# Will this change to a Trainium2 kernel pass its check?

The kernel runs 4 model parts in a row (aimv2, gmlpb, mamba370, rnnt) on the 8 cores of one Trainium2 chip. It is written with Tile and Bass and kept as a source tree under src/, which a build step joins into one file. The check builds it, runs it in the instruction-level simulator with the race detector on, and compares the outputs with a reference. The source before the change passes.

## The change

~~~diff
--- a/src/aimv2/down.py
+++ b/src/aimv2/down.py
@@ -13,16 +13,16 @@
     c = k.dve(k.nc.vector.tensor_tensor(k["y0_0"][:, cols], bank[0:ABC, :], k["x1_0"][:, cols], ALU.add))
     finished(k, "y0_0", (k.dve, c))
     return c
-def rest_sums(k, bank):
+def rest_sums(k, bank, lo, hi):
     nc = k.nc
-    for f in range(TILES):
+    for f in range(lo, hi):
         for n in range(2):
             k.stream.ready(nc.tensor, f"down{n}{f // 8}")
             last = nc.tensor.matmul(bank[D * n:D * n + D, :], k["hid"][:, f, ABC:ABC + D], k[f"down{n}{f // 8}"][:, f % 8, :], start=f == 0, stop=f == TILES - 1)
-    c = k.pe(last)
-    for n in range(2):
-        for j in range(3):
-            k.stream.release(f"down{n}{j}", k.pe, c)
+        if f == hi - 1:
+            k.pe(last)
+        if f % 2:
+            yield
 def rest_out(k, bank):
     k.pe.hold(k.nc.vector)
     finished(k, "y0_1", (k.dve, k.dve(k.nc.vector.tensor_tensor(k["y0_1"][:], bank[:], k["x1_1"][:], ALU.add))))
--- a/src/mamba370/sequence.py
+++ b/src/mamba370/sequence.py
@@ -1,5 +1,5 @@
 from src.aimv2.down import first_out, rest_sums
-from src.common.pe import warm
+from src.common.pe import Feed, warm
 from src.common.section import behind, finished, section
 from src.mamba370 import link
 from src.mamba370.mix import Mix
@@ -35,6 +35,7 @@
         p.conv(0)
         got, copied = link.links(k, [(k.dve, p.u[3]), (k.act, mix.rows), *p.evac.values()], [k.bank[1], k.bank[2], k.bank[0]])
         p.conv(1)
+        finished(k, "pre", (k.pe, k.pe.n))
         k.dve.hold(nc.tensor, mix.columns)
         p.gate(0, k.bank[7])
         mix.spread(2)
@@ -52,6 +53,7 @@
         mix.fade(3)
         p.gate(1, k.bank[2])
         k.stream.release("wf", k.pe, k.pe.n)
+        k.stream.issue("mwo11")
         mix.join(2)
         first = mix.finish(0, nc.gpsimd, k.pool)
         mix.product(2, vd)
@@ -63,5 +65,5 @@
         finished(k, "send5_0", (k.pool, first))
         finished(k, "send5_1", (k.dve, end))
         behind(k)
-        rest_sums(k, k.bank[0])
+        Feed(rest_sums(k, k.bank[0], 0, 8)).drain()
 
--- a/src/rnnt/last.py
+++ b/src/rnnt/last.py
@@ -1,4 +1,4 @@
-from src.aimv2.down import rest_out
+from src.aimv2.down import rest_out, rest_sums
 from src.common.dims import LN_EXP, SIGMOID
 from src.common.pe import Feed, warm
 from src.common.section import behind, finished, section
@@ -11,11 +11,8 @@
     with section(k, "last"):
         nc.scalar.preload_act_table_set(LN_EXP)
         gained, squared = own.gains_out(k)
-        rest_out(k, k.bank[0])
         k.dve.hold(nc.gpsimd, gained[1])
         padded = k.pool(nc.gpsimd.memset(k["trC"][:], 0.0))
-        k.dve.hold(nc.sync, gained[1])
-        k.stream.issue("mwo11")
         first = Feed(own.w_out(k, 0, gained, lambda: k.act.hold(nc.vector, scale), k.bank[2]))
         first.take(4)
         scale = own.sums(k, squared[1], k.bank[1])
@@ -27,7 +24,7 @@
         k.stream.issue("rup0")
         k.stream.issue("rdn0")
         half = []
-        rest = Feed(own.w_out(k, 1, gained, lambda: None, k.bank[1]))
+        rest = Feed(own.w_out(k, 1, gained, lambda: None, k.bank[1]), rest_sums(k, k.bank[0], 8, 22))
         def between(i):
             if rest.take(2) < 2:
                 k.stream.issue("rdn1")
@@ -37,6 +34,8 @@
         def after(i):
             if i == 7:
                 statistics(k, 0, half[0])
+            if i == 8:
+                rest_out(k, k.bank[0])
         end = loop(k, ready, between, after)
         nc.scalar.preload_act_table_set(LN_EXP)
         end = mlp(k, end)
~~~

## Review

The change drops the releases of down{n}{j} in src/aimv2/down.py, moves the issue of mwo11 from src/rnnt/last.py to src/mamba370/sequence.py, and splits rest_sums over two sections. From those names in the diff: where are mwo11, the down tiles, hid, x1_1 and the stream's issue, ready and release named across src?

~~~text
$ grep -rnE 'mwo11|down\{|down[01][0-2]|"hid"|x1_1|y0_1|"pre"|class Stream|def (issue|ready|release|finished|section|behind)\b' src
src/aimv2/down.py:7:        k.stream.ready(nc.tensor, f"down{n}{f // 8}")
src/aimv2/down.py:8:        last = nc.tensor.matmul(bank[0:ABC, :], k["hid"][:, f, 0:ABC], k[f"down{n}{f // 8}"][:, f % 8, :], start=f == 0, stop=f == TILES - 1)
src/aimv2/down.py:20:            k.stream.ready(nc.tensor, f"down{n}{f // 8}")
src/aimv2/down.py:21:            last = nc.tensor.matmul(bank[D * n:D * n + D, :], k["hid"][:, f, ABC:ABC + D], k[f"down{n}{f // 8}"][:, f % 8, :], start=f == 0, stop=f == TILES - 1)
src/aimv2/down.py:25:            k.stream.release(f"down{n}{j}", k.pe, c)
src/aimv2/down.py:28:    finished(k, "y0_1", (k.dve, k.dve(k.nc.vector.tensor_tensor(k["y0_1"][:], bank[:], k["x1_1"][:], ALU.add))))
src/aimv2/project.py:7:    x0, x1 = k["x1_0"], k["x1_1"]
src/aimv2/project.py:25:    x0, x1, h0, h1 = k["x1_0"], k["x1_1"], k["h2_0"], k["h2_1"]
src/aimv2/plan.py:31:    "x1_1": (W + 4096, [128, 512], F32),
src/aimv2/plan.py:36:    "y0_1": (W + 14400, [128, 512], BF16),
src/aimv2/plan.py:38:    "hid": (W + 32768, [128, 22, OWN], BF16),
src/aimv2/dense.py:12:ISSUE = {1: "down01", 2: "win1", 3: "win0", 5: "wout1"}
src/aimv2/dense.py:27:        def behind(g):
src/aimv2/loads.py:14:DOWN = [[(f"down{n}{j}", [128, 8, 512], _down(n, j, cnt)) for j, cnt in enumerate((8, 8, 6))] for n in range(2)]
src/aimv2/gate_up.py:11:    h2T, hid = k["h2T"], k["hid"]
src/schedule.py:41:    rest, = outputs.gather(k, ("y0_rest", k["y0_1"][:]))
src/common/section.py:3:def section(k, name):
src/common/section.py:18:def finished(k, names, *at):
src/common/section.py:21:def behind(k):
src/common/stream.py:4:class Stream:
src/common/stream.py:25:    def issue(self, upto):
src/common/stream.py:34:    def ready(self, engine, *names):
src/common/stream.py:38:    def release(self, name, lane, count, last=True):
src/gmlpb/dense_out.py:20:        k.stream.issue("down12")
src/gmlpb/spatial.py:20:                    k.stream.issue("down10")
src/mamba370/project.py:6:    k.pool(nc.gpsimd.memset(k["pre"][:, :, 0:4], 0.0))
src/mamba370/project.py:27:        n = lane(copy(k["pre"][:, f, 4:516], bank[:]))
src/mamba370/project.py:35:            last = nc.tensor.matmul(bank[:], k["dtap"][:, 4 * f + j, :], k["pre"][:, f, 1 + j:513 + j], start=j == 0, stop=j == 3)
src/mamba370/plan.py:13:    "pre": (W + 24544, [128, 4, 516], BF16),
src/rnnt/last.py:18:        k.stream.issue("mwo11")
~~~

The grep placed the stream's issue, ready and release at src/common/stream.py lines 25, 34 and 38, and a release by name is dropped for down{n}{j}. From line 4 of that file: how does the stream pick a slot for a tile, what does issue wait for, and what happens if a tile is never released?

~~~text
$ cat -n src/common/stream.py | sed -n '1,60p'
1	from src.common.arena import RING, SLOT, SLOTS
2	from src.common.lanes import Lane
3	from src.common.section import finished
4	class Stream:
5	    def __init__(self, k, loads, slots):
6	        self.k, self.loads, self.next = k, loads, 0
7	        self.lane = [Lane(k.tc, f"slot{s}") for s in range(SLOTS)]
8	        self.slot = {load[0]: s for load, s in zip(loads, slots, strict=True)}
9	        self.holder, self.freed = {}, set()
10	        self.credit, self.arrival = {}, {}
11	        k.lanes += self.lane
12	        k.loose |= set(self.lane)
13	    def restart(self):
14	        self.credit, self.arrival = {}, {}
15	    def take(self, engine):
16	        name, shape, _ = self.loads[self.next]
17	        s = self.slot[name]
18	        old = self.holder.get(s)
19	        assert old is None or old in self.freed, f"{name} would overwrite {old}, which is still in use"
20	        for lane, count in self.credit.pop(s, ()):
21	            lane.hold(engine, count)
22	        self.holder[s] = name
23	        self.next += 1
24	        return self.k.place(name, RING + SLOT * s, shape)
25	    def issue(self, upto):
26	        k = self.k
27	        while upto not in self.holder.values() or self.holder[self.slot[upto]] != upto:
28	            name, _, parts = self.loads[self.next]
29	            t, lane = self.take(k.nc.sync), self.lane[self.slot[name]]
30	            for where, src in parts(k):
31	                lane.dma(k.nc.sync.dma_start(out=t[where], in_=src))
32	            self.arrival[name] = lane.n
33	            finished(k, name, (lane, lane.n))
34	    def ready(self, engine, *names):
35	        for name in names:
36	            if name in self.arrival:
37	                self.lane[self.slot[name]].hold(engine, self.arrival[name])
38	    def release(self, name, lane, count, last=True):
39	        s = self.slot[name]
40	        arrived = [(self.lane[s], self.arrival[name])] if name in self.arrival else []
41	        finished(self.k, name, *arrived, (lane, count))
42	        if last:
43	            self.credit[s] = ((lane, count),)
44	            self.freed.add(name)
~~~

The stream refuses a load by an assertion at line 19 of src/common/stream.py when the slot's old holder is not in freed, and restart at line 13 empties credit and arrival. From loads, slots, restart, issue and RING named there: which slot does each load take, and where are restart and each issue called?

~~~text
$ grep -rnE 'Stream\(|restart\(|\.issue\(|\.release\(|RING|SLOTS?\b|LOADS|DOWN\b|MWO|mwo' src
src/main.py:25:    k.stream = Stream(k, schedule.LOADS, schedule.SLOT)
src/aimv2/down.py:25:            k.stream.release(f"down{n}{j}", k.pe, c)
src/aimv2/project.py:21:        k.stream.release(f"wo{j}", pe, c)
src/aimv2/dense.py:19:        k.stream.issue("wpg")
src/aimv2/dense.py:31:                k.stream.issue(ISSUE[g])
src/aimv2/attention.py:28:        k.stream.issue("up4")
src/aimv2/loads.py:14:DOWN = [[(f"down{n}{j}", [128, 8, 512], _down(n, j, cnt)) for j, cnt in enumerate((8, 8, 6))] for n in range(2)]
src/aimv2/gate_up.py:29:                        k.stream.release(name, pe, c)
src/schedule.py:13:LOADS = [*gmlpb_loads.POSITION, *aimv2_loads.FIRST, *mamba_loads.W_IN, *aimv2_loads.DOWN[0], *gmlpb_loads.W_IN, *gmlpb_loads.W_OUT,
src/schedule.py:14:         *aimv2_loads.DOWN[1], *mamba_loads.W_OUT[0], *rnnt_loads.GATES, *mamba_loads.W_OUT[1], *rnnt_loads.DENSE]
src/schedule.py:15:SLOT = [*range(14), 1,
src/common/section.py:5:        lane.restart()
src/common/section.py:6:    k.stream.restart()
src/common/arena.py:8:RING = 86 * KB
src/common/arena.py:9:SLOT = 8 * KB
src/common/arena.py:10:SLOTS = 14
src/common/arena.py:11:EXTRA = RING + SLOT * SLOTS
src/common/stream.py:1:from src.common.arena import RING, SLOT, SLOTS
src/common/stream.py:7:        self.lane = [Lane(k.tc, f"slot{s}") for s in range(SLOTS)]
src/common/stream.py:13:    def restart(self):
src/common/stream.py:24:        return self.k.place(name, RING + SLOT * s, shape)
src/common/lanes.py:4:    def restart(self):
src/gmlpb/dense_in.py:69:        k.stream.release(f"win{j}", pe, pe.n)
src/gmlpb/dense_out.py:20:        k.stream.issue("down12")
src/gmlpb/dense_out.py:24:            k.stream.release(f"wout{h}", pe, c)
src/gmlpb/position.py:12:            k.stream.release(name, k.pool, c)
src/gmlpb/spatial.py:20:                    k.stream.issue("down10")
src/mamba370/sequence.py:18:        k.stream.issue("rback0")
src/mamba370/sequence.py:24:        k.stream.issue("mwo10")
src/mamba370/sequence.py:54:        k.stream.release("wf", k.pe, k.pe.n)
src/mamba370/own.py:39:            k.stream.ready(nc.tensor, f"mwo{n}0", f"mwo{n}1")
src/mamba370/own.py:41:        last = nc.tensor.matmul(bank[0:AB, :], k["mg"][:, q // 8, q % 8, :], k[f"mwo{n}{tile // 8}"][:, tile % 8, :], start=q == 0, stop=q == 15)
src/mamba370/own.py:45:                k.stream.release(f"mwo{n}{h}", pe, c)
src/mamba370/weights.py:19:    k.stream.release(name, dve, dve(last), last=part > 0)
src/mamba370/loads.py:12:W_OUT = [[(f"mwo{n}{h}", [128, 8, 512], _out(n, h)) for h in range(2)] for n in range(2)]
src/rnnt/drive.py:28:        k.stream.release(f"rin{h}", pe, c)
src/rnnt/last.py:18:        k.stream.issue("mwo11")
src/rnnt/last.py:27:        k.stream.issue("rup0")
src/rnnt/last.py:28:        k.stream.issue("rdn0")
src/rnnt/last.py:33:                k.stream.issue("rdn1")
(42 lines in all)
~~~

Line 25 of src/main.py passes schedule.LOADS and schedule.SLOT, whose start is at lines 13 and 15 of src/schedule.py, and restart is called at src/common/section.py line 6. From those two names: which slots do the six down tiles, the mwo tiles and the rnnt loads share, and in what order do the sections run?

~~~text
$ cat -n src/schedule.py | sed -n '1,60p'
1	from src.aimv2 import loads as aimv2_loads
2	from src.aimv2.attention import attention
3	from src.aimv2.dense import dense
4	from src.common import exchange, outputs
5	from src.common.dims import AB, ABC
6	from src.gmlpb import loads as gmlpb_loads
7	from src.gmlpb.dense_out import dense_out
8	from src.gmlpb.spatial import spatial
9	from src.mamba370 import loads as mamba_loads
10	from src.mamba370.sequence import sequence
11	from src.rnnt.last import last
12	from src.rnnt import loads as rnnt_loads
13	LOADS = [*gmlpb_loads.POSITION, *aimv2_loads.FIRST, *mamba_loads.W_IN, *aimv2_loads.DOWN[0], *gmlpb_loads.W_IN, *gmlpb_loads.W_OUT,
14	         *aimv2_loads.DOWN[1], *mamba_loads.W_OUT[0], *rnnt_loads.GATES, *mamba_loads.W_OUT[1], *rnnt_loads.DENSE]
15	SLOT = [*range(14), 1,
16	        0, 2, 3,
17	        4, 5, 6,
18	        7, 8, 9, 10, 11,
19	        12, 13, 1,
20	        0, 2,
21	        7, 8, 9, 10,
22	        11, 3,
23	        7, 8, 0, 2, 11]
24	def run(k):
25	    outs = k.outs
26	    attention(k)
27	    turn = "R e S t -> S e R t"
28	    exchange.send(k, (k["recv1a"][:], k["send1a"][:], turn), (k["recv1b"][:], k["send1b"][:], turn))
29	    dense(k)
30	    exchange.send(k, (k["recv2"][:], k["gvn"][:].rearrange("p (s f) -> p s f", s=8), "R t S f -> S t R f"))
31	    spatial(k)
32	    exchange.send(k, *[(k[f"recv3_{q}"][:], k[f"send3_{q}"][:], "R f S t -> S f R t") for q in range(2)])
33	    dense_out(k)
34	    exchange.send(k, (k["recv4"][:], k["send4"][:], "R p q l -> S p R q l"))
35	    sequence(k)
36	    exchange.send(k, *[(k[f"recv5_{f}"][:], k[f"send5_{f}"][:], "R p S l -> S p R l") for f in range(2)])
37	    last(k)
38	    arrived = k.nc.gpsimd.tensor_copy(k["ghalf"][0:1, 0:1], k["sq"][0:1, 0, 0, 0:1])
39	    with k.tc.issue_after(arrived.ins):
40	        y1, first = outputs.gather(k, ("y1_all", k["y1"][:]), ("y0_first", k["y0_0"][:]))
41	    rest, = outputs.gather(k, ("y0_rest", k["y0_1"][:]))
42	    outputs.store(k, outs[1], y1, ABC)
43	    y2, = outputs.gather(k, ("y2_all", k["y2"][:]))
44	    outputs.store(k, outs[0], first, ABC)
45	    outputs.store_last(k, outs[0], rest)
46	    outputs.store(k, outs[2], y2, AB)
47	    outputs.store_halves(k, outs[3], outputs.gather_halves(k, k["y3"]))
~~~

The grep for restart put its caller at src/common/section.py lines 5 and 6, and the diff itself adds a call of finished on pre and keeps behind before rest_sums. From those names: what do section, finished and behind do to the lanes, to tiles and to waits across a section's end?

~~~text
$ cat -n src/common/section.py | sed -n '1,40p'
1	from contextlib import contextmanager
2	@contextmanager
3	def section(k, name):
4	    for lane in k.lanes:
5	        lane.restart()
6	    k.stream.restart()
7	    k.used, k.early, done = {}, {}, {}
8	    with k.tc.tile_critical(name=name, done=done):
9	        yield
10	        ends = [(lane, lane.n) for lane in k.lanes if lane.n and lane not in k.loose]
11	        for tensor_name, tensor in k.used.items():
12	            for lane, count in k.early.get(tensor_name, ends):
13	                done.setdefault((lane.sem, count), []).append(tensor[:])
14	        for lane in k.lanes:
15	            if lane.n:
16	                done.setdefault((lane.sem, lane.n), [])
17	    k.used = None
18	def finished(k, names, *at):
19	    for n in [names] if isinstance(names, str) else names:
20	        k.early[n] = at
21	def behind(k):
22	    t = k["scrap"]
23	    k.dve(k.nc.vector.memset(t[0:1, 0:1], 0.0))
24	    k.act(k.nc.scalar.copy(t[32:33, 0:1], k["eps"][32:33, :]))
25	    if k.pool.n:
26	        k.pool.hold(k.nc.gpsimd)
27	        k.pool(k.nc.gpsimd.memset(t[64:65, 0:1], 0.0))
~~~

Lines 15-23 of src/schedule.py list slots 7, 8, 0, 2 and 11 last; early finishes in src/common/section.py replace the section-end waits at line 12. Open hazards: mwo11's slot 3, pre's early end, bank 0 staying open, hid and x1_1 living longer, rest_out before all sums. The diff calls loop with between and after: when does each run in src/rnnt/loop.py, and on which banks?

~~~text
$ cat -n src/rnnt/loop.py | sed -n '1,80p'
1	from src.common.dims import A, ACT, ALU, BF16, SEQ, STEPS
2	from src.common.pe import mm
3	R, N, Z, TURN = 4, 5, 2, 6
4	BACK = ((R, 1), (N, 0), (Z, 2))
5	DRIVE = ((R, 0, 0, 0), (N, 64, 0, 128), (Z, 0, 1, 0))
6	def turn(k, slot, src, ready):
7	    nc, pe, dve = k.nc, k.pe, k.dve
8	    dve.hold(nc.tensor, ready)
9	    pt = k.bank[TURN][:].bitcast(BF16)
10	    pe.hold(nc.vector, pe(nc.tensor.transpose(pt[:, 0:128], src, k["ident"][:])))
11	    c = dve(nc.vector.tensor_copy(k["trT"][:, slot, :], pt[:, 0:128]))
12	    if slot:
13	        view = pt[:, 0:128].rearrange("p (g b) -> p g b", g=4)[:, :, 0:SEQ]
14	        dve(nc.vector.tensor_copy(k["trC"][:, :, SEQ * (slot - 1):SEQ * slot], view))
15	    return c
16	def drive_part(k, i, free):
17	    for (bank, row, gate, lo), (lane, c) in zip(DRIVE, free):
18	        lane.hold(k.nc.tensor, c)
19	        for g in range(4):
20	            mm(k, k.bank[bank][32 * g:32 * g + 32, lo:lo + 128], k["sel"][row:row + A, i, :], k["drive"][row:row + A, gate, 128 * g:128 * g + 128], True)
21	def loop(k, ready, between, after):
22	    nc, pe, act, dve = k.nc, k.pe, k.act, k.dve
23	    state = [k["state0"], k["state1"]]
24	    hb, rg, zg, ng, rn, rn2, zh, omz, nt = (k[n] for n in ("hb", "rg", "zg", "ng", "rn", "rn2", "zh", "omz", "nt"))
25	    first = dve(nc.vector.tensor_copy(state[0][:], k["h0"][:]))
26	    flipped = turn(k, 0, k["h0"][:], first)
27	    for lane, c in ready:
28	        lane.hold(nc.tensor, c)
29	    k.stream.ready(nc.tensor, "rback0", "rback1")
30	    drive_part(k, 0, [(dve, 0)] * 3)
31	    for i in range(STEPS):
32	        old, new = state[i % 2], state[1 - i % 2]
33	        dve.hold(nc.tensor, flipped)
34	        done = {}
35	        for bank, gate in BACK:
36	            for kt in range(4):
37	                for g in range(4):
38	                    w = k[f"rback{kt // 2}"][:, kt % 2, gate, 128 * g:128 * g + 128]
39	                    last = mm(k, k.bank[bank][32 * g:32 * g + 32, 0:128], k["trT"][:, i, 32 * kt:32 * kt + 32], w, False, kt == 3)
40	            done[bank] = pe(last)
41	        pe.hold(nc.scalar, done[R])
42	        r_read = act(nc.scalar.activation(rg[:], k.bank[R][:, 0:128], ACT.Sigmoid))
43	        pe.hold(nc.scalar, done[Z])
44	        z_read = act(nc.scalar.activation(zg[:], k.bank[Z][:, 0:128], ACT.Sigmoid))
45	        act.hold(nc.vector, r_read)
46	        pe.hold(nc.vector, done[N])
47	        dve(nc.vector.tensor_tensor(rn[:], rg[:], k.bank[N][:, 0:128], ALU.mult))
48	        dve.hold(nc.vector)
49	        n_read = dve(nc.vector.tensor_tensor(rn2[:], rn[:], k.bank[N][:, 128:256], ALU.add))
50	        if i + 1 < STEPS:
51	            drive_part(k, i + 1, [(act, r_read), (dve, n_read), (act, z_read)])
52	        dve.hold(nc.scalar, n_read)
53	        act.hold(nc.vector, z_read)
54	        act(nc.scalar.activation(ng[:], rn2[:], ACT.Tanh))
55	        dve(nc.vector.tensor_tensor(zh[:], zg[:], old[:], ALU.mult))
56	        dve(nc.vector.tensor_scalar(omz[:], zg[:], -1.0, 1.0, ALU.mult, ALU.add))
57	        act.hold(nc.vector)
58	        dve.hold(nc.vector)
59	        dve(nc.vector.tensor_tensor(nt[:], ng[:], omz[:], ALU.mult))
60	        dve.hold(nc.vector)
61	        c = dve(nc.vector.tensor_tensor(hb[:], nt[:], zh[:], ALU.add))
62	        dve(nc.vector.tensor_tensor(new[:], nt[:], zh[:], ALU.add))
63	        between(i)
64	        flipped = turn(k, i + 1, hb[:], c)
65	        after(i)
66	    for h in range(2):
67	        k.stream.release(f"rback{h}", pe, pe.n)
68	    return dve.n
~~~

The diff feeds own.w_out and then rest_sums into one Feed, and src/mamba370/own.py lines 39, 41 and 45 name the mwo tiles. Their yields against the steps of loop decide whether rest_out comes after the last sum: where does w_out yield and release, and which banks, tiles and waits do its neighbours use?

~~~text
$ cat -n src/mamba370/own.py | sed -n '1,60p'
1	from src.common.dims import AB, ACT, ALU
2	from src.common.pe import flip, flip_out
3	from src.common.norms import rstd
4	from src.common.section import finished
5	from src.common.vectors import column
6	from src.mamba370.config import INNER
7	def norm_in(k, ready, bank):
8	    nc, dve, act, y, st = k.nc, k.dve, k.act, k["y1"], k["mstats"]
9	    dve.hold(nc.vector, ready)
10	    c = dve(nc.vector.scalar_tensor_tensor(k["mjunk"][:], y[0:AB, :], 1 / 512, y[0:AB, :], ALU.mult, ALU.mult, accum_out=st[0:AB, 0:1]))
11	    act.hold(nc.vector, rstd(k, st[0:AB, 1:2], st[0:AB, 0:1], [(dve, c)]))
12	    c = dve(nc.vector.tensor_scalar(k["hn"][:], y[0:AB, :], st[0:AB, 1:2], None, ALU.mult))
13	    dve.hold(nc.tensor, c)
14	    view, c = flip(k, bank, k["hn"][:], AB, 4)
15	    return flip_out(k, k["send4"][:], view, c)
16	def gains_out(k):
17	    nc, g = k.nc, column(k, "mamba370_g_o", 16).rearrange("p (c f) -> p f c", f=2)
18	    gained, squared = [], []
19	    for f in range(2):
20	        m = k[f"recv5_{f}"]
21	        gained.append(k.dve(nc.vector.tensor_tensor(k["mg"][:, f], m[:], g[:, f].unsqueeze(2).to_broadcast([128, 8, AB]), ALU.mult)))
22	        squared.append(k.act(nc.scalar.activation(k["sq"][:, f], m[:], ACT.Square)))
23	    return gained, squared
24	def sums(k, squared, bank):
25	    nc, pe, st = k.nc, k.pe, k["mstats"]
26	    k.act.hold(nc.tensor, squared)
27	    for q in range(16):
28	        last = nc.tensor.matmul(bank[0:AB, 0:1], k["sq"][:, q // 8, q % 8, :], k["ones"][:, 0:1], start=q == 0, stop=q == 15)
29	    c = pe(last)
30	    finished(k, "sq", (k.act, squared), (pe, c))
31	    pe.hold(nc.vector, c)
32	    c = k.dve(nc.vector.tensor_scalar(st[0:AB, 4:5], bank[0:AB, 0:1], 1 / INNER, None, ALU.mult))
33	    return rstd(k, st[0:AB, 5:6], st[0:AB, 4:5], [(k.dve, c)])
34	def w_out(k, n, gained, scale, bank):
35	    nc, pe = k.nc, k.pe
36	    for q in range(16):
37	        if q % 8 == 0:
38	            k.dve.hold(nc.tensor, gained[q // 8])
39	            k.stream.ready(nc.tensor, f"mwo{n}0", f"mwo{n}1")
40	        tile = 2 * (q % 8) + q // 8
41	        last = nc.tensor.matmul(bank[0:AB, :], k["mg"][:, q // 8, q % 8, :], k[f"mwo{n}{tile // 8}"][:, tile % 8, :], start=q == 0, stop=q == 15)
42	        if q == 15:
43	            c = pe(last)
44	            for h in range(2):
45	                k.stream.release(f"mwo{n}{h}", pe, c)
46	            pe.hold(nc.vector, c)
47	            scale()
48	            c = k.dve(nc.vector.scalar_tensor_tensor(k["y2"][:, 512 * n:512 * n + 512], bank[0:AB, :], k["mstats"][0:AB, 5:6], k["y1"][0:AB, :], ALU.mult, ALU.add))
49	            finished(k, "y2", (k.dve, c))
50	        if q % 2:
51	            yield
~~~

The diff reorders src/rnnt/last.py, whose between and after drive the Feed and rest_out, and whose issue of mwo11 moves away. In the whole old file, which order do the issues, the sums, the loop and the later users of the banks take, and does anything finish the feed before rest_out would run?

~~~text
$ cat -n src/rnnt/last.py | sed -n '1,60p'
1	from src.aimv2.down import rest_out
2	from src.common.dims import LN_EXP, SIGMOID
3	from src.common.pe import Feed, warm
4	from src.common.section import behind, finished, section
5	from src.mamba370 import own
6	from src.rnnt.drive import drive
7	from src.rnnt.loop import loop
8	from src.rnnt.mlp import mlp, residual, statistics
9	def last(k):
10	    nc = k.nc
11	    with section(k, "last"):
12	        nc.scalar.preload_act_table_set(LN_EXP)
13	        gained, squared = own.gains_out(k)
14	        rest_out(k, k.bank[0])
15	        k.dve.hold(nc.gpsimd, gained[1])
16	        padded = k.pool(nc.gpsimd.memset(k["trC"][:], 0.0))
17	        k.dve.hold(nc.sync, gained[1])
18	        k.stream.issue("mwo11")
19	        first = Feed(own.w_out(k, 0, gained, lambda: k.act.hold(nc.vector, scale), k.bank[2]))
20	        first.take(4)
21	        scale = own.sums(k, squared[1], k.bank[1])
22	        nc.scalar.preload_act_table_set(SIGMOID)
23	        first.drain()
24	        ready = k.dve.n
25	        ready = drive(k, ready)
26	        k.pool.hold(nc.vector, padded)
27	        k.stream.issue("rup0")
28	        k.stream.issue("rdn0")
29	        half = []
30	        rest = Feed(own.w_out(k, 1, gained, lambda: None, k.bank[1]))
31	        def between(i):
32	            if rest.take(2) < 2:
33	                k.stream.issue("rdn1")
34	                warm(k, k.bank[3], 4)
35	            if i == 6:
36	                half.append(residual(k, 0, k.dve.n))
37	        def after(i):
38	            if i == 7:
39	                statistics(k, 0, half[0])
40	        end = loop(k, ready, between, after)
41	        nc.scalar.preload_act_table_set(LN_EXP)
42	        end = mlp(k, end)
43	        finished(k, "y3", (k.dve, end))
44	        behind(k)
~~~

The w_out lines yield at eight odd q and rest_sums(8, 22) at seven odd f, 15 takes in all, two per step before rest_out at i equal to 8; banks in loop are 4, 5, 2 and 6. From bank 0 and x1_1 at W + 4096 and hid at W + 32768: which banks and offsets do drive, residual, statistics and the tiles of src/rnnt use?

~~~text
$ grep -rnE '\(W|W \+|W,|bank\[|bank\b.*=|"r(up|dn|in|back)|EXTRA|RING|FIXED|KEEP|^def ' src/rnnt
src/rnnt/drive.py:3:def drive(k, ready):
src/rnnt/drive.py:7:    view, c = flip(k, k.bank[7], k["y2"][0:A, 0:512], A, 4)
src/rnnt/drive.py:9:    k.stream.ready(nc.tensor, "rin0", "rin1")
src/rnnt/drive.py:14:                ps = k.bank[bank][row:row + A, :]
src/rnnt/drive.py:16:                    last = mm(k, ps, xT[:, kt, :], k[f"rin{kt // 2}"][:, kt % 2, gate, :], kt == 0)
src/rnnt/drive.py:22:            act(nc.scalar.copy(out[0:A, 0, :], k.bank[2][0:A, :]))
src/rnnt/drive.py:24:            dve(nc.vector.tensor_copy(out[64:64 + A, 0, :], k.bank[2][64:64 + A, :]))
src/rnnt/drive.py:26:            act(nc.scalar.copy(out[0:A, 1, :], k.bank[3][0:A, :]))
src/rnnt/drive.py:28:        k.stream.release(f"rin{h}", pe, c)
src/rnnt/last.py:9:def last(k):
src/rnnt/last.py:14:        rest_out(k, k.bank[0])
src/rnnt/last.py:19:        first = Feed(own.w_out(k, 0, gained, lambda: k.act.hold(nc.vector, scale), k.bank[2]))
src/rnnt/last.py:21:        scale = own.sums(k, squared[1], k.bank[1])
src/rnnt/last.py:27:        k.stream.issue("rup0")
src/rnnt/last.py:28:        k.stream.issue("rdn0")
src/rnnt/last.py:30:        rest = Feed(own.w_out(k, 1, gained, lambda: None, k.bank[1]))
src/rnnt/last.py:33:                k.stream.issue("rdn1")
src/rnnt/last.py:34:                warm(k, k.bank[3], 4)
src/rnnt/loop.py:6:def turn(k, slot, src, ready):
src/rnnt/loop.py:9:    pt = k.bank[TURN][:].bitcast(BF16)
src/rnnt/loop.py:16:def drive_part(k, i, free):
src/rnnt/loop.py:20:            mm(k, k.bank[bank][32 * g:32 * g + 32, lo:lo + 128], k["sel"][row:row + A, i, :], k["drive"][row:row + A, gate, 128 * g:128 * g + 128], True)
src/rnnt/loop.py:21:def loop(k, ready, between, after):
src/rnnt/loop.py:29:    k.stream.ready(nc.tensor, "rback0", "rback1")
src/rnnt/loop.py:38:                    w = k[f"rback{kt // 2}"][:, kt % 2, gate, 128 * g:128 * g + 128]
src/rnnt/loop.py:39:                    last = mm(k, k.bank[bank][32 * g:32 * g + 32, 0:128], k["trT"][:, i, 32 * kt:32 * kt + 32], w, False, kt == 3)
src/rnnt/loop.py:40:            done[bank] = pe(last)
src/rnnt/loop.py:42:        r_read = act(nc.scalar.activation(rg[:], k.bank[R][:, 0:128], ACT.Sigmoid))
src/rnnt/loop.py:44:        z_read = act(nc.scalar.activation(zg[:], k.bank[Z][:, 0:128], ACT.Sigmoid))
src/rnnt/loop.py:47:        dve(nc.vector.tensor_tensor(rn[:], rg[:], k.bank[N][:, 0:128], ALU.mult))
src/rnnt/loop.py:49:        n_read = dve(nc.vector.tensor_tensor(rn2[:], rn[:], k.bank[N][:, 128:256], ALU.add))
src/rnnt/loop.py:67:        k.stream.release(f"rback{h}", pe, pe.n)
src/rnnt/mlp.py:7:def residual(k, h, ready):
src/rnnt/mlp.py:12:            out, cols = k.bank[BANK[h]][32 * j:32 * j + 32, 0:128], slice(128 * j, 128 * j + 128)
src/rnnt/mlp.py:18:def statistics(k, h, count):
src/rnnt/mlp.py:21:    dve(nc.vector.tensor_tensor(x3[:, h, :], k.bank[BANK[h]][:, 0:128], k["bo"][:], ALU.add))
src/rnnt/mlp.py:26:def norm(k):
src/rnnt/mlp.py:30:    warm(k, k.bank[3], 3)
src/rnnt/mlp.py:32:    c = pe(nc.tensor.matmul(k.bank[1][:, 0:2], k["fold4"][:], rows[:, 0], start=True, stop=True))
src/rnnt/mlp.py:34:    dve(nc.vector.tensor_copy(mean, k.bank[1][:, 0:2]))
(81 lines in all)
~~~

The last result showed drive on bank 7 with its copies from banks 2 and 3 and norm on banks 1 and 3, but did not show what BANK[h] of residual and statistics is, nor any rnnt tile offset; the list was cut. From BANK there and from hid at W + 32768: is BANK[0] bank 0, and which rnnt tiles lie over hid or over x1_1 at W + 4096?

~~~text
$ grep -rnE '^BANK|for .*bank|": \([A-Z]+( \+ |,)|^ *[A-Z_]+ = |bank\[0\]|bank\[\(|bank\[[a-z]' src/rnnt
src/rnnt/drive.py:10:    for bank, at in ((2, 0), (3, 1)):
src/rnnt/drive.py:14:                ps = k.bank[bank][row:row + A, :]
src/rnnt/config.py:2:EPS = 1e-5
src/rnnt/last.py:14:        rest_out(k, k.bank[0])
src/rnnt/loop.py:4:BACK = ((R, 1), (N, 0), (Z, 2))
src/rnnt/loop.py:5:DRIVE = ((R, 0, 0, 0), (N, 64, 0, 128), (Z, 0, 1, 0))
src/rnnt/loop.py:17:    for (bank, row, gate, lo), (lane, c) in zip(DRIVE, free):
src/rnnt/loop.py:20:            mm(k, k.bank[bank][32 * g:32 * g + 32, lo:lo + 128], k["sel"][row:row + A, i, :], k["drive"][row:row + A, gate, 128 * g:128 * g + 128], True)
src/rnnt/loop.py:35:        for bank, gate in BACK:
src/rnnt/loop.py:39:                    last = mm(k, k.bank[bank][32 * g:32 * g + 32, 0:128], k["trT"][:, i, 32 * kt:32 * kt + 32], w, False, kt == 3)
src/rnnt/mlp.py:5:HALF = 30
src/rnnt/mlp.py:6:BANK = (7, 0)
src/rnnt/plan.py:4:PLAN = {
src/rnnt/plan.py:5:    "rrow": (W, [1, GATES], BF16),
src/rnnt/plan.py:6:    "rxT": (W + 41760, [128, 4, A], BF16),
src/rnnt/plan.py:7:    "drive": (W + 42272, [128, 2, DIM], BF16),
src/rnnt/plan.py:8:    "trT": (W + 45344, [128, STEPS + 1, 128], BF16),
src/rnnt/plan.py:9:    "state0": (W + 48160, [128, 128], F32),
src/rnnt/plan.py:10:    "state1": (W + 48672, [128, 128], F32),
src/rnnt/plan.py:11:    "hb": (W + 49184, [128, 128], BF16),
src/rnnt/plan.py:13:    "trC": (W + 53536, [128, 4, 64], BF16),
src/rnnt/plan.py:14:    "bo": (W + 3072, [128, 128], BF16),
src/rnnt/plan.py:15:    "bmd": (W + 3328, [128, 128], BF16),
src/rnnt/plan.py:16:    "x3": (W + 54048, [128, 2, 128], F32),
src/rnnt/plan.py:17:    "rhn": (W + 55072, [128, 2, 128], BF16),
src/rnnt/plan.py:18:    "rhT": (W + 55584, [128, 4, 64], BF16),
src/rnnt/plan.py:19:    "rtmp": (W + 56096, [128, 4, 64], F32),
src/rnnt/plan.py:20:    "rhid": (W + 57120, [128, 16, 64], BF16),
src/rnnt/plan.py:21:    "y3": (W + 59168, [128, 2, 128], BF16),
src/rnnt/plan.py:22:    "rstats": (W + 59680, [128, 24], F32),
src/rnnt/loads.py:1:ALL = slice(None)
src/rnnt/loads.py:13:GATES = [(f"rin{h}", [128, 2, 3, 512], _gates("rnnt_w_in", h, [(0, 0, 3)])) for h in range(2)]
src/rnnt/loads.py:15:DENSE = [("rwo", [128, 4, 512], _plain("rnnt_w_o", 0, 512, 0, 512))]
~~~

BANK is (7, 0), so residual at i equal to 6 takes bank 7; rnnt tiles printed lie at W to W + 3584 or from W + 41760, beside hid and x1_1. The diff gives pre an early end and reads hid in last beside mg, sq and recv5. From pre at W + 24544 and hid at W + 32768: where do mamba370's tiles lie, and who uses wf?

~~~text
$ grep -rnE '": \((W|[A-Z]+) ?[+,]|: \(W|wf|finished\(|def (conv|gate)|pe\(last|W_IN|issue\(' src/mamba370
src/mamba370/mix.py:47:        self.read[h] = k.pe(last)
src/mamba370/link.py:10:    pe.hold(nc.vector, pe(last))
src/mamba370/project.py:20:            last = k.nc.tensor.matmul(bank[0:m, :], k["wf"][:, kt, lo:lo + m], k["mhT"][:, kt, :], start=kt == 0, stop=kt == 3)
src/mamba370/project.py:21:        return k.pe(last)
src/mamba370/project.py:30:    def conv(self, f):
src/mamba370/project.py:36:        self.u[f] = self.silu(k["u"][:, f, :], bank, k.pe(last))
src/mamba370/project.py:38:    def gate(self, f, bank):
src/mamba370/sequence.py:18:        k.stream.issue("rback0")
src/mamba370/sequence.py:24:        k.stream.issue("mwo10")
src/mamba370/sequence.py:54:        k.stream.release("wf", k.pe, k.pe.n)
src/mamba370/sequence.py:62:        finished(k, ["rrow", "bo", "bmd"], (k.io[0], rows))
src/mamba370/sequence.py:63:        finished(k, "send5_0", (k.pool, first))
src/mamba370/sequence.py:64:        finished(k, "send5_1", (k.dve, end))
src/mamba370/plan.py:6:    "dtap": (W + 41728, [128, 16, 128], BF16),
src/mamba370/plan.py:7:    "hn": (W + 16896, [AB, 512], BF16),
src/mamba370/plan.py:8:    "mjunk": (W + 17920, [AB, 512], BF16),
src/mamba370/plan.py:9:    "send4": (W + 18944, [128, 4, AB], BF16),
src/mamba370/plan.py:10:    "mstats": (W + 64896, [128, 8], F32),
src/mamba370/plan.py:11:    "recv4": (RECV + 8704, [128, CORES, 4, AB], BF16),
src/mamba370/plan.py:12:    "mhT": (W + 20448, [128, 4, T], BF16),
src/mamba370/plan.py:13:    "pre": (W + 24544, [128, 4, 516], BF16),
src/mamba370/plan.py:14:    "u": (W + 28672, [128, 4, T], BF16),
src/mamba370/plan.py:15:    "zs": (W + 9728, [128, 2, T], BF16),
src/mamba370/plan.py:17:    "parts": (EXTRA + 256, [128, 4, 12], BF16),
src/mamba370/plan.py:18:    "run3": (W + 47872, [12, T], BF16),
src/mamba370/plan.py:19:    "th0": (W + 49920, [128, T], BF16),
src/mamba370/plan.py:20:    "th1": (W + 50944, [128, T], BF16),
src/mamba370/plan.py:21:    "runc": (W + 51968, [128, 4, 4], F32),
src/mamba370/plan.py:22:    "dtc": (W + 52032, [128, 4, 4], F32),
src/mamba370/plan.py:23:    "vd": (W + 52096, [128, 4, 4, 64], BF16),
src/mamba370/plan.py:24:    "gtd": (W + 54144, [128, 4, 128], BF16),
src/mamba370/plan.py:25:    "gto": (W + 55168, [128, 768], BF16),
src/mamba370/plan.py:26:    "fdd0": (W + 56704, [128, 4, 128], BF16),
src/mamba370/plan.py:27:    "fdo0": (W + 57728, [128, 768], BF16),
src/mamba370/plan.py:28:    "fdo1": (W + 16896, [128, 768], BF16),
src/mamba370/plan.py:29:    "fdd1": (W + 18432, [128, 4, 128], BF16),
src/mamba370/plan.py:30:    "dg": (W + 59264, [128, 4, 128], F32),
src/mamba370/plan.py:31:    **{f"ltd{i}": (W + 61312 + 1024 * i, [128, 4, 128], BF16) for i in range(2)},
src/mamba370/plan.py:32:    **{f"lto{i}": (W + (63360 if i == 0 else 8192), [128, 768], BF16) for i in range(2)},
src/mamba370/plan.py:33:    "mix": (W + 6144, [128, T], F32),
(59 lines in all)
~~~

The last result showed pre ending at 24544 + 4 x 516 x 2 = 28672, where u starts, and wf read at src/mamba370/project.py line 20 with a pe count at line 21; mg, sq and recv5 were cut off. From those names, conv in the diff and Feed: where do those tiles lie, is any conv after conv(1), and what does take do?

~~~text
$ grep -rnE '\.conv\(|"(mg|sq)": |f?"recv5_[^"]*": |f?"send5_[^"]*": |\bOWN\b.*= |STEPS.*= |class Feed|def (take|drain|place|__getitem__)|next\(|\.used\b|chain\(|\bp\.gate\(|wf", \[|residual\(k|dve\.hold\(nc\.tensor, (ready|count)' src
src/aimv2/norm.py:33:    def drain(self, i):
src/aimv2/dense.py:40:        k.dve.hold(nc.tensor, ready)
src/aimv2/scores.py:6:        self.k, self.ring, self.copied, self.row_count, self.used = k, Ring(banks), copied, {}, {}
src/aimv2/scores.py:28:            k.pe.hold(nc.vector, self.used["diag"])
src/aimv2/scores.py:33:        self.used["diag"] = k.pe(nc.tensor.matmul(bank[:, 0:n], k["ones"][:], k["diag"][:, 0:cnt, :], start=True, stop=True))
src/aimv2/scores.py:34:        k.pe.hold(nc.scalar, self.used["diag"])
src/aimv2/scores.py:36:            k.pe.hold(nc.scalar, self.used[b - 2])
src/aimv2/attend.py:19:        self.scores.used[b] = c = k.pe(last)
src/aimv2/attend.py:49:    def place(self, b):
src/aimv2/gate_up.py:13:    dve.hold(nc.tensor, ready)
src/aimv2/gate_up.py:22:                    last = nc.tensor.matmul(pair[which][:, OWN * i:OWN * i + OWN], w[:, kt, :], h2T[:, kt, :], start=kt == 0, stop=kt == 7)
src/common/section.py:7:    k.used, k.early, done = {}, {}, {}
src/common/section.py:11:        for tensor_name, tensor in k.used.items():
src/common/section.py:17:    k.used = None
src/common/kit.py:7:    def __getitem__(self, b):
src/common/kit.py:10:        if self.k.used is not None:
src/common/kit.py:11:            self.k.used[f"bank{b}"] = self.k.arena.bank[b]
src/common/kit.py:20:        self.kept, self.used = {}, None
src/common/kit.py:26:    def place(self, name, offset, shape, dtype=BF16):
src/common/kit.py:28:        if self.used is not None:
src/common/kit.py:29:            self.used[name] = t
src/common/kit.py:31:    def __getitem__(self, name):
src/common/kit.py:34:        if self.used is not None:
src/common/kit.py:35:            self.used[name] = self.kept[name]
src/common/arena.py:18:    def place(self, name, offset, shape, dtype=BF16):
src/common/dims.py:6:STEPS, SEQ = 10, 6
src/common/dims.py:8:AB, ABC, OWN = A + B, A + B + C, A + B + C + D
src/common/stream.py:15:    def take(self, engine):
src/common/lanes.py:21:    def take(self, *engines):
src/common/pe.py:18:class Feed:
src/common/pe.py:23:    def take(self, n=1):
src/common/pe.py:27:                    next(self.queue[0])
src/common/pe.py:34:    def drain(self):
src/gmlpb/dense_in.py:23:    k.dve.hold(nc.tensor, ready)
src/mamba370/link.py:5:    dve.hold(nc.tensor, ready)
src/mamba370/sequence.py:29:        p.conv(2)
src/mamba370/sequence.py:32:        p.conv(3)
src/mamba370/sequence.py:35:        p.conv(0)
src/mamba370/sequence.py:37:        p.conv(1)
src/mamba370/sequence.py:39:        p.gate(0, k.bank[7])
(56 lines in all)
~~~

The last result closed the conv order (2, 3, 0, 1 at src/mamba370/sequence.py lines 29 to 37) and Feed's queue (src/common/pe.py line 27 steps queue[0]); it did not show the offsets of mg, sq and recv5. That possible overlap with hid stays open and is weighed as unlikely. Does the simulator pass the changed kernel?

## Verdict

1. The change splits the down sums over sequence and last, moves rest_out to step 8, loads mwo11 earlier and ends pre early.
2. Slots: src/schedule.py lines 15-23 give the down tiles 4, 5, 6, 12, 13 and 1; the later entries are 0, 2, 7-11 and 3, so the assertion at stream.py line 19 does not need their releases.
3. mwo11 takes slot 3, likely wf's. wf is read by PE (project.py line 20); its release precedes the issue, and stream.py lines 20-21 hold sync on that count. In last, section.py lines 10-16 carry the arrival.
4. pre: conv on PE reads it (line 35), counts at line 36, in order 2, 3, 0, 1; the new count follows conv(1).
5. Completeness: w_out has 8 yields and rest_sums 7, through one queue. Two per step finish f = 21 at i = 7; rest_out follows at i = 8 and holds PE's count.
6. Bank 0 weighs most. Loop uses 4, 5, 2 and 6, w_out 1, warm 3, residual(0) 7. BANK[1] is 0, likely used in mlp after loop. At i = 9 turn holds PE on a DVE count later than rest_out's (loop.py lines 8, 61-65), so that write is ordered.
7. The printed rnnt tiles miss x1_1 and hid's likely extent. The offsets of mg, sq and recv5 were not seen: open, judged unlikely to fire.

Forecast: passes.

## The check

~~~text
tile_stack_aimv2_gmlpb_mamba370_rnnt.py: 50 modules, 1969 lines
Relative error of output 0 in the simulator: 3.386e-03
Relative error of output 1 in the simulator: 5.304e-03
Relative error of output 2 in the simulator: 7.124e-03
Relative error of output 3 in the simulator: 8.392e-03
1 passed
~~~

## What the pass rests on

The run answered the question: the changed kernel passes, with 3.386e-03 on output 0, and the offsets of mg, sq and recv5 stay unread. The order that matters most is rest_out at i equal to 8 after the last sums. From class Feed at src/common/pe.py line 18: does take step the first generator to its end before the second, so that the step count can be stated?

~~~text
$ cat -n src/common/pe.py | sed -n '14,42p'
14	    tiles = view.shape[1]
15	    for t in range(tiles):
16	        last = k.nc.vector.tensor_scalar(out[:, t, :], view[:, t, :], cols[:, t:t + 1], cols[:, tiles + t:tiles + t + 1], ALU.mult, ALU.add)
17	    return k.dve(last)
18	class Feed:
19	    def __init__(self, *pieces):
20	        self.queue = list(pieces)
21	    def add(self, *pieces):
22	        self.queue += pieces
23	    def take(self, n=1):
24	        for i in range(n):
25	            while self.queue:
26	                try:
27	                    next(self.queue[0])
28	                    break
29	                except StopIteration:
30	                    self.queue.pop(0)
31	            else:
32	                return i
33	        return n
34	    def drain(self):
35	        while self.take():
36	            pass
37	def warm(k, bank, n, columns=512):
38	    for _ in range(n):
39	        last = k.nc.tensor.matmul(bank[:, 0:columns], k["ones"][:], k["ones"][:, 0:1].to_broadcast([128, columns]), start=True, stop=True)
40	    return k.pe(last)
~~~

The lines showed that Feed empties the first generator before the second: w_out ends at step 3, and steps 4 to 7 carry the two-per-step takes of rest_sums. A read of bank 0 before stop at f equal to TILES - 1 would meet an open accumulation. From that stop flag in src/aimv2/down.py: does the library check reads of an unfinished accumulation?

~~~text
$ grep -rnE 'accumulation group|accumulat.*(pending|open|unfinished|stop)|(pending|open|unfinished).*accumulat|pending_zero|zero region|stop=True|stop flag' lib/concourse
(library or docs, not printed)
~~~

The grep in lib/concourse gave two lines, kernels/einsum.py 718 and numerics/pe.py 38, and neither shows a check on reads of an unfinished accumulation. With Feed emptying w_out in steps 0 to 3, step 4 has emitted rest_sums for f from 8 to 11, and f from 12 to 21 follow in steps 5 to 7. What does the check report when rest_out runs after step 4?

The step number 8 in after guards that rest_out reads bank 0 once all 22 tiles of hid are summed, for Feed emits f = 21 in step 7. After step 4 the PE hold covers f = 0 to 11 and y0_1 lacks ten tiles. The later matmuls stay ordered behind the read: drive_part in step 5 holds PE on n_read (src/rnnt/loop.py lines 49 to 51), a later DVE count than rest_out's, and between comes after it. The kernel should fail by values of output 0, with no race.

~~~diff
--- a/src/rnnt/last.py
+++ b/src/rnnt/last.py
@@ -34,7 +34,7 @@
         def after(i):
             if i == 7:
                 statistics(k, 0, half[0])
-            if i == 8:
+            if i == 4:
                 rest_out(k, k.bank[0])
         end = loop(k, ready, between, after)
         nc.scalar.preload_act_table_set(LN_EXP)
~~~

Wrong values are likely: the build and the run should complete without a race, and the comparison should reject output 0, whose relative error should rise far above 3.386e-03, while outputs 1, 2 and 3 should keep their errors.

~~~text
tile_stack_aimv2_gmlpb_mamba370_rnnt.py: 50 modules, 1969 lines
E   concourse.bass_interp.WorkerFailure: Worker process crashed during simulation: 1 (exit code 1), 2 (exit code 1), 3 (exit code 1), 4 (exit code 1), 5 (exit code 1), 6 (exit code 1), 7 (exit code 1), 8 (exit code 1)
E   Worker 1 raised RuntimeError: Attempt to read from psum tensor bank0 but that data is in the middle of an accumulation group.
E   caused by RuntimeError: in instruction I-3332: OpDebugInfo(OpDebugInfoData { op_name: None, tensorizer_id: None, filename: Some("tile_stack_aimv2_gmlpb_mamba370_rnnt.py"), lineno: Some(873), bass_funcname: Some("aimv2_down__rest_out"), kernel_name: Some("test_tile_stack_aimv2_gmlpb_mamba370_rnnt:timed_kernel"), 
E   (The other workers' errors are in this exception's `raised`, and on stderr.)
1 failed
~~~

## Why

With rest_out at i = 8 the change passes: Feed empties w_out in steps 0 to 3 of loop, then rest_sums, whose f = 21 matmuls with stop set are issued in step 7, before rest_out reads bank 0. With only that step moved to i = 4, f = 12 to 21 were still to come, and Worker 1 raised RuntimeError in rest_out on its read of bank0. The runs do not isolate the early mwo11 load, the early end of pre or the dropped down releases.

The verdict held. The try's forecast slipped in taking it that a read of unfinished sums would complete with wrong values; the read itself was refused, and no relative error was printed.

In these runs rest_out's read of bank 0 held after the f = 21 matmuls with stop set, and failed when issued after f = 11.

Read before the verdict: src/common/stream.py:1-60, src/schedule.py:1-60, src/common/section.py:1-40, src/rnnt/loop.py:1-80, src/mamba370/own.py:1-60, src/rnnt/last.py:1-60.
